# Will this change to a Trainium2 kernel pass its check?

The kernel runs 3 model parts in a row (pe, gru, lumina) on the 8 cores of one Trainium2 chip. It is written with Tile and Bass and kept as a source tree under src/, which a build step joins into one file. The check builds it, runs it in the instruction-level simulator with the race detector on, and compares the outputs with a reference. The source before the change passes.

## The change

~~~diff
--- a/src/common/banks.py
+++ b/src/common/banks.py
@@ -38,9 +38,9 @@
     ("mean", (3, 4), "l_qkv", "l_qkv", ()),
     ("l_v", (6, 7), "l_qkv", "l_qkv", ()),
     ("l_score", (0, 1, 2), "l_att", "l_att", ()),
-    ("l_max", (3, 4, 5), "l_att", "l_att", ()),
+    ("l_max", (3, 4, 6), "l_att", "l_att", ()),
     ("l_out", (3, 4, 5), "l_att", "l_att", ("l_max",)),
-    ("l_row", (6, 7), "l_att", "l_att", ()),
+    ("l_row", (7, 2), "l_att", "l_att", ("l_score",)),
     ("warm_att", (7,), "l_att", "l_att", ("l_row",)),
     ("early", (7,), "l_att", "l_att", ("l_row", "warm_att")),
     ("part", (0, 1, 2, 6), "l_wo", "l_wo", ()),
--- a/src/lumina/attention.py
+++ b/src/lumina/attention.py
@@ -2,7 +2,7 @@
 from src.common.names import ACT, AXIS, P
 from src.lumina.config import HEADS, SCALE, TILES, TOKENS
 BANKS_MAX, BANKS_ROW, BANKS_SCORE, BANKS_OUT = (banks.of(n) for n in ("l_max", "l_row", "l_score", "l_out"))
-def run(k, turns, v, beside, idle):
+def run(k, turns, v, beside, idle, spare):
     nc, sb = k.nc, k.sb
     maxima, rows, probs, done = {}, {}, {}, {}
     turns[2].hold(k.pe)
@@ -17,6 +17,7 @@
     for h in range(HEADS):
         copier = (k.act, k.act, k.dve)[h]
         rows[h] = copier, softmax.max_rows(k, sb.l_m2[:, 2 * h : 2 * h + 2], maxima[h], TILES, ring, sb.l_qa[64:65, h], copier)
+    spare()
     for h in range(HEADS):
         ps = sb.bank(BANKS_SCORE[h])
         k.pe.after(*rows[h])
--- a/src/lumina/layer.py
+++ b/src/lumina/layer.py
@@ -19,8 +19,8 @@
         self.turn = enter.spread_angles(k, self.batch)
     def make(self):
         self.mark = self.turn()
-def weigh_heads(k, turns, v, early):
-    mixed = attention.run(k, turns, v, early.seed, early.make)
+def weigh_heads(k, turns, v, early, spare):
+    mixed = attention.run(k, turns, v, early.seed, early.make, spare)
     early.keep()
     output.partials(k, mixed)
 def middle(k, x, idle, fill):
--- a/src/lumina/plan.py
+++ b/src/lumina/plan.py
@@ -70,7 +70,7 @@
 AFTER_TRUNK = ("l_recv", "l_h2all", "l_rsall", "l_u", "l_bgu", "l_PT", "l_lnr", "l_rl", "l_m2", "l_send", "l_x2", "l_x2b", "l_c", "l_sq2", "l_rstd", "l_h2", "l_hid", "l_sg", "l_y", "l_yn", "g_yT")
 def trunk_use(rows):
     return [row[0] for row in rows if row[0] not in AFTER_TRUNK]
-HEADS_USE = ("k_mats", "k_minus", "pe_y0", "g_hT", "g_w_o", "g_b_o", "g_yT", "l_qa", "l_ka", "l_va", "l_m2", "l_PT", "l_lnr", "l_rl", "l_mix", "l_w_o", "l_send", "l_recv")
+HEADS_USE = ("k_mats", "k_minus", "v_cols", "pe_x2", "pe_y0", "g_hT", "g_w_o", "g_b_o", "g_yT", "l_qa", "l_ka", "l_va", "l_m2", "l_PT", "l_lnr", "l_rl", "l_mix", "l_w_o", "l_send", "l_recv")
 MIDDLE_USE = ("k_mats", "k_eps", "v_cols", "w_dn_last", "pe_hid", "pe_x2", "pe_y0", "pe_y0n", "g_yT", "g_y1", "l_mod", "l_g2", "l_recv", "l_x2", "l_xT", "l_x2b", "l_c", "l_sq2", "l_rstd", "l_h2", "l_h2all", "l_rsall", "l_w_gate", "l_w_up", "l_sh2", "l_bgu")
 TAIL_USE = (
     "k_mats", "l_mod", "l_recv", "l_x2", "l_h2all", "l_rsall", "l_u", "l_bgu", "l_w_gate", "l_w_up", "l_w_down", "l_sg", "l_hid", "l_send", "l_y", "l_yn",
--- a/src/schedule.py
+++ b/src/schedule.py
@@ -41,10 +41,9 @@
         wide_rows, narrow_rows = (0, sb.pe_y0n[:, 0, 0:768], (k.act, wide)), (8, sb.pe_y0n[0:32, 1, 0:768], (k.act, narrow))
         k.x.to_first([y0.pieces(k, wide_rows, narrow_rows), y1.pieces(k, (4, sb.g_y1[0:32, 1], (k.act, last)))])
         turns, v = project.run(k, folded, angles.mark, ones, seventh.some)
-        mlp.output_chunk(k, y, 7, seventh.ps, seventh.mark)
     early = gru.Early(k, g)
     with passage(k, "heads", plan.HEADS_USE):
-        lumina.weigh_heads(k, turns, v, early)
+        lumina.weigh_heads(k, turns, v, early, lambda: mlp.output_chunk(k, y, 7, seventh.ps, seventh.mark))
     shifted = []
     def send_early():
         free = (k.act, k.act.n), (k.dve, k.dve.n)
~~~

## Review

The change moves PSUM bank assignments for l_max and l_row and delays mlp.output_chunk into the heads passage. How does src/common/banks.py assign banks, and which tensors share banks 2, 5, 6 and 7?

~~~text
$ cat -n src/common/banks.py | sed -n '1,80p'
1	from src.common.stages import STAGES
2	ROWS = (
3	    ("tile", (0, 1), "start", "qkv", ()),
4	    ("q", (2,), "start", "qkv", ()),
5	    ("k", (3,), "start", "qkv", ()),
6	    ("pair", (4, 5), "start", "qkv", ()),
7	    ("v", (6,), "start", "qkv", ()),
8	    ("spare", (7,), "start", "qkv", ()),
9	    ("max", (0, 1, 2), "att", "att", ()),
10	    ("max_first", (1, 2, 3, 4), "att", "att", ("max",)),
11	    ("score", (3, 4, 5), "att", "att", ("max_first",)),
12	    ("out", (6, 7), "att", "att", ()),
13	    ("mod", (5,), "att", "att", ("score",)),
14	    ("own", (1, 2), "att", "att", ("max", "max_first")),
15	    ("wo0", (0,), "att", "att", ("max",)),
16	    ("norm0", (1, 2), "att", "att", ("max", "max_first", "own")),
17	    ("wo1", (0,), "wo", "wo", ()),
18	    ("norm1", (1, 2), "wo", "wo", ()),
19	    ("up0", (3, 4, 0, 1), "wo", "up", ("wo1", "norm1")),
20	    ("wo2", (5,), "wo", "wo", ()),
21	    ("norm2", (6, 7), "wo", "wo", ()),
22	    ("up", (2, 5, 6, 7), "up", "up", ()),
23	    ("down", (0, 1, 2, 3), "down", "down", ()),
24	    ("rows0", (4, 7), "gru_out", "gru_out", ()),
25	    ("gate_rx", (0, 1), "gru", "gru", ()),
26	    ("gate_z", (2, 3), "gru", "gru", ()),
27	    ("gate_h", (4,), "gru", "gru", ()),
28	    ("state", (5, 6), "down", "gru", ()),
29	    ("warm_gru", (7,), "gru", "gru", ()),
30	    ("shift", (7, 3), "gru", "gru", ("gate_z", "warm_gru")),
31	    ("angles", (1,), "gru", "gru", ("gate_rx",)),
32	    ("late", (1, 3), "gru", "gru_out", ("gate_rx", "gate_z", "shift", "angles")),
33	    ("norm_x", (0, 2), "gru_out", "l_in", ()),
34	    ("rows1_late", (5,), "gru_out", "l_in", ()),
35	    ("down_last", (5,), "l_in", "l_qkv", ("rows1_late",)),
36	    ("warm_in", (3,), "l_in", "l_in", ()),
37	    ("pack", (0, 1, 2), "l_qkv", "l_qkv", ()),
38	    ("mean", (3, 4), "l_qkv", "l_qkv", ()),
39	    ("l_v", (6, 7), "l_qkv", "l_qkv", ()),
40	    ("l_score", (0, 1, 2), "l_att", "l_att", ()),
41	    ("l_max", (3, 4, 5), "l_att", "l_att", ()),
42	    ("l_out", (3, 4, 5), "l_att", "l_att", ("l_max",)),
43	    ("l_row", (6, 7), "l_att", "l_att", ()),
44	    ("warm_att", (7,), "l_att", "l_att", ("l_row",)),
45	    ("early", (7,), "l_att", "l_att", ("l_row", "warm_att")),
46	    ("part", (0, 1, 2, 6), "l_wo", "l_wo", ()),
47	    ("sum", (7, 0), "l_wo", "l_wo", ("part",)),
48	    ("rows1_early", (2,), "l_wo", "l_wo", ("part",)),
49	    ("l_norm", (3, 4), "l_wo", "l_wo", ()),
50	    ("warm_wo2", (5,), "l_wo", "l_wo", ()),
51	    ("down_late", (5,), "l_wo", "l_wo", ("warm_wo2",)),
52	    ("shift2", (6,), "l_wo", "l_wo", ("part",)),
53	    ("rows0_late", (6,), "l_wo", "l_wo", ("part", "shift2")),
54	    ("gate", (0, 2), "l_ff", "l_ff", ()),
55	    ("gated", (1, 6), "l_ff", "l_ff", ()),
56	    ("part2", (3, 4, 5, 7), "l_down", "l_down", ()),
57	    ("sum2", (0, 6), "l_down", "l_down", ()),
58	    ("rows2", (1, 2, 3, 4), "l_down", "l_down", ("part2",)),
59	)
60	def checked(rows):
61	    stage, table = STAGES.index, {}
62	    for i, (name, banks, first, last, _) in enumerate(rows):
63	        for other, others, a, b, _ in rows[:i]:
64	            meet = stage(first) <= stage(b) and stage(a) <= stage(last) and set(banks) & set(others)
65	            assert not meet or other in rows[i][4], (other, name)
66	        table[name] = banks
67	    return table
68	TABLE = checked(ROWS)
69	def of(name):
70	    banks = TABLE[name]
71	    return banks[0] if len(banks) == 1 else banks
~~~

The assertion at lines 60-67 still accepts the new rows: l_row (7, 2) meets l_score (0, 1, 2) and lists it, and l_max (3, 4, 6) meets l_out, which lists it. down_last keeps bank 5, declared up to l_qkv, while l_out also uses bank 5. In what order does attention.py write banks 2, 5, 6 and 7, and where does spare() fall?

~~~text
$ cat -n src/lumina/attention.py | sed -n '1,70p'
1	from src.common import banks, softmax
2	from src.common.names import ACT, AXIS, P
3	from src.lumina.config import HEADS, SCALE, TILES, TOKENS
4	BANKS_MAX, BANKS_ROW, BANKS_SCORE, BANKS_OUT = (banks.of(n) for n in ("l_max", "l_row", "l_score", "l_out"))
5	def run(k, turns, v, beside, idle):
6	    nc, sb = k.nc, k.sb
7	    maxima, rows, probs, done = {}, {}, {}, {}
8	    turns[2].hold(k.pe)
9	    k.pe.after(k.act, v)
10	    for h in range(HEADS):
11	        ps = sb.bank(BANKS_MAX[h])
12	        for t in range(TILES):
13	            inst = nc.tensor.matmul(ps[:, t * TOKENS : (t + 1) * TOKENS], lhsT=sb.l_qa[:, h, t * P : (t + 1) * P], rhs=sb.l_ka[:, h], start=True, stop=True)
14	        k.dve.after(k.pe, k.pe.mark(inst))
15	        maxima[h] = k.dve.mark(nc.vector.reduce_max(out=sb.l_m2[:, 2 * h : 2 * h + 2], in_=ps.rearrange("p (t n) -> p t n", t=TILES), axis=AXIS.X))
16	    ring = softmax.Pass(BANKS_ROW)
17	    for h in range(HEADS):
18	        copier = (k.act, k.act, k.dve)[h]
19	        rows[h] = copier, softmax.max_rows(k, sb.l_m2[:, 2 * h : 2 * h + 2], maxima[h], TILES, ring, sb.l_qa[64:65, h], copier)
20	    for h in range(HEADS):
21	        ps = sb.bank(BANKS_SCORE[h])
22	        k.pe.after(*rows[h])
23	        for t in range(TILES):
24	            inst = nc.tensor.matmul(ps[:, t * TOKENS : (t + 1) * TOKENS], lhsT=sb.l_ka[:, h, t * P : (t + 1) * P], rhs=sb.l_qa[:, h], start=True, stop=True)
25	        k.act.after(k.pe, k.pe.mark(inst))
26	        probs[h] = k.act.mark(nc.scalar.activation(out=sb.l_PT[:, h].rearrange("p t n -> p (t n)"), in_=ps, func=ACT.Exp, scale=SCALE))
27	    for h in range(HEADS):
28	        k.pe.after(k.dve, maxima[h])
29	        beside(h)
30	        for t in range(TILES):
31	            done[h] = softmax.value_unit(k, sb.bank(BANKS_OUT[h])[:, 0:TOKENS], sb.l_va[:, t, h], sb.l_PT[:, h, t], probs[h], t == 0, t == TILES - 1)
32	    idle()
33	    mixed = {}
34	    for group in ((0, 1), (2,)):
35	        slot = group[0] // 2
36	        for h in group:
37	            mine, sums = softmax.halves(h == 1)
38	            k.act.after(k.pe, done[h])
39	            inst = softmax.log(k, sb.l_lnr[mine, slot], sb.bank(BANKS_OUT[h])[sums, 0:TOKENS])
40	        k.act.chain(inst)
41	        rows = slice(0, 64 * len(group))
42	        k.dve.after(k.act, k.act.mark(softmax.inverse(k, sb.l_rl[rows, slot], sb.l_lnr[rows, slot])))
43	        for h in group:
44	            mine = softmax.halves(h == 1)[0]
45	            k.dve.after(k.pe, done[h])
46	            mixed[h] = k.dve.mark(nc.vector.tensor_mul(sb.l_mix[mine, h // 2], sb.bank(BANKS_OUT[h])[mine, 0:TOKENS], sb.l_rl[mine, slot]))
47	    return mixed
~~~

Where does src/schedule.py place the seventh chunk around the heads passage?

~~~text
$ cat -n src/schedule.py | sed -n '1,80p'
1	from concourse import mybir
2	from src.common import banks, tables
3	from src.common.results import Rows
4	from src.common.sections import passage
5	from src.common.warm import warm
6	from src.gru import layer as gru
7	from src.gru.output import rows as rows_of
8	from src.lumina import enter, fold, plan, project
9	from src.lumina import layer as lumina
10	from src.lumina import mlp as mlp_of_lumina
11	from src.pe import layer as pe
12	from src.pe import mlp
13	def run(k):
14	    with k.tc.manual_schedule(engines={mybir.EngineType.SP}):
15	        stages(k)
16	def stages(k):
17	    sb = k.sb
18	    y0, y0_last, y1 = Rows(k, "y0", 10, 768), Rows(k, "y0_last", 10, 256), Rows(k, "y1", 6, 768)
19	    y2 = [Rows(k, "y2a", 2, 768), Rows(k, "y2b", 2, 768)]
20	    with passage(k, "trunk", plan.trunk_use(sb.rows), (), (y0, y1)):
21	        y, entry, angles = pe.run(k)
22	        angles.spread(k)
23	        ones, folded, y0_rows = enter.blank(k), fold.Fold(k), mlp.RowsOf(k, y, banks.of("rows0"))
24	        weights = lumina.Late(k)
25	        g, late = gru.run(k, entry, weights.beside, folded, angles.make)
26	        x, free = enter.norm_and_send(k, g, late, lambda: y0_rows.turn(range(3)))
27	        weights.behind()
28	        folded.scale()
29	        folded.weights()
30	        last = rows_of(k, sb.l_xT[:, 0:6], (k.dve, x), banks.of("rows1_late"), sb.g_y1[:, 1], k.act)
31	        y0_rows.turn(range(3, 6))
32	        wide, narrow = y0_rows.copy(slice(0, 768))
33	        for line, mark in free:
34	            k.pe.after(line, mark)
35	        project.seed(k, folded, (0,))
36	        seventh = mlp.LateChunk(k, 7, banks.of("down_last"), [(k.act, last)])
37	        k.pe.after(k.act, narrow)
38	        project.seed(k, folded, (1,))
39	        enter.blank_rows(k)
40	        k.x.arrived(k.pool, "nall")
41	        wide_rows, narrow_rows = (0, sb.pe_y0n[:, 0, 0:768], (k.act, wide)), (8, sb.pe_y0n[0:32, 1, 0:768], (k.act, narrow))
42	        k.x.to_first([y0.pieces(k, wide_rows, narrow_rows), y1.pieces(k, (4, sb.g_y1[0:32, 1], (k.act, last)))])
43	        turns, v = project.run(k, folded, angles.mark, ones, seventh.some)
44	        mlp.output_chunk(k, y, 7, seventh.ps, seventh.mark)
45	    early = gru.Early(k, g)
46	    with passage(k, "heads", plan.HEADS_USE):
47	        lumina.weigh_heads(k, turns, v, early)
48	    shifted = []
49	    def send_early():
50	        free = (k.act, k.act.n), (k.dve, k.dve.n)
51	        mark = early.rows()
52	        shifted.append(mlp_of_lumina.shift_columns(k, free))
53	        k.x.arrived(k.pool, "att1")
54	        k.x.to_first([y1.pieces(k, (0, sb.g_y1[0:64, 0], mark))])
55	    with passage(k, "middle", plan.MIDDLE_USE, (y0, y1), (y0_last,)):
56	        sixth = mlp.LateChunk(k, 6, banks.of("down_late"))
57	        x2 = lumina.middle(k, x, send_early, sixth.some)
58	        mlp.output_chunk(k, y, 6, sixth.ps, sixth.mark)
59	        wide, narrow = mlp.late_rows(k, y, banks.of("rows0_late"))
60	        warm(k, banks.of("warm_wo2"), 5)
61	        k.x.arrived(k.pool, "h2b")
62	        y0_last.spread(k, (0, sb.pe_y0n[:, 0, 768:1024], (k.act, wide)), (8, sb.pe_y0n[0:32, 1, 768:1024], (k.act, narrow)))
63	        for out in (y0, y1):
64	            out.arrived(k, k.sp)
65	        k.x.arrived(k.sp, "h2b")
66	        tables.use(k, tables.SILU)
67	    y0.store(k, k.outs[0], slice(0, 768), (k.nc.sync,) * 2)
68	    y1.store(k, k.outs[1])
69	    with passage(k, "wide", (), (y0_last,)):
70	        y0_last.arrived(k, k.sp)
71	    y0_last.store(k, k.outs[0], slice(768, 1024))
72	    with passage(k, "tail", plan.TAIL_USE, y2[:1], y2[1:]):
73	        mlp_of_lumina.run(k, x2, shifted[0], lambda part, rows, *ready: k.x.to_first([y2[part].pieces(k, (0, rows, *ready))]))
74	        k.x.departed(k.pool, k.x.so_far())
75	        y2[0].arrived(k, k.sp)
76	    y2[0].store(k, k.outs[2], slice(0, 768))
77	    with passage(k, "last", (), y2[1:]):
78	        y2[1].arrived(k, k.sp)
79	    y2[1].store(k, k.outs[2], slice(768, 1536), (k.nc.sync, k.nc.scalar))
~~~

attention.py line 31 writes bank 5 for head 2 as l_out, with waits at line 28 (maxima) and on probs[h]; schedule.py line 44 reads the seventh chunk from bank 5 before the heads passage in the unchanged code, and v_cols, pe_x2 users remain open. Where are output_chunk, LateChunk, hold and the PSUM helpers defined and used?

~~~text
$ grep -rnE 'output_chunk|LateChunk|def hold|def max_rows|def value_unit|class Pass|def passage|def turn|def weigh_heads|\.hold\(|pe_x2|v_cols|def mark|def after|def chain' src
src/pe/first.py:28:    def turn(self, t):
src/pe/norm.py:30:def turn(k, s, t, banks, spare, idle):
src/pe/output.py:24:            self.mark = k.dve.mark(nc.vector.tensor_tensor(out=sb.pe_x2e[:, rows], in0=ps, in1=bias, op=ALU.add))
src/pe/output.py:30:        self.x = sb.pe_x2e[:, :, self.cols]
src/pe/output.py:32:            self.c, self.xb, sq, rs, self.h2 = sb.pe_c0[:, :, :], sb.pe_x2b0[:, :, :], sb.pe_sq0[:, :, :], sb.pe_rs0[:, :, :], sb.pe_h2a[:, :, :]
src/pe/output.py:35:            self.c, self.xb, sq, rs, self.h2 = c[:, :, :], sb.pe_x2b[:, :, late], sb.pe_sq[:, :, late], sb.pe_rstd[:, :, late], sb.pe_h2[:, :, late]
src/pe/layer.py:45:    def after_maxes():
src/pe/mlp.py:50:    k.x2_moved = k.pool.mark(k.nc.gpsimd.tensor_add(k.sb.pe_x2[:, :, cols], k.sb.pe_x2e[:, :, cols], bias))
src/pe/mlp.py:51:def output_chunk(k, y, m, ps, mark):
src/pe/mlp.py:55:            out=k.sb.pe_y0[:, m], in0=ps, scalar=vectors.col(k, "pe_ls_m", m), in1=k.sb.pe_x2[:, m], op0=ALU.mult, op1=ALU.add
src/pe/mlp.py:72:        output_chunk(k, y, m, ps, k.pe.mark(inst))
src/pe/mlp.py:76:class LateChunk:
src/pe/mlp.py:95:    def turn(self, chunks):
src/pe/project.py:75:        before.hold(k.pe)
src/pe/plan.py:36:    ("pe_x2e", W_QKV, (P, 8, 160), F32, "att", "up"),
src/pe/plan.py:37:    ("pe_x2", A0, (P, 8, 160), F32, "up", "l_wo"),
src/pe/plan.py:39:    ("pe_x2b0", A0 + 27328, (P, 8, FIRST), BF, "att", "att"),
src/pe/plan.py:43:    ("pe_x2b", A0 + 5120, (P, 8, 96), BF, "wo", "wo"),
src/pe/attention.py:82:def turn(k, s, j):
src/pe/attention.py:88:def turned(k, j, t):
src/pe/attention.py:105:        p.turns[0, which].hold(k.pe)
src/pe/attention.py:111:        p.turns[i, 1].hold(k.pe)
src/gru/state.py:8:def turn_part(k, part, matrix, parity, first, last):
src/gru/state.py:33:def turn(k, g, s, zh, new, between):
src/schedule.py:36:        seventh = mlp.LateChunk(k, 7, banks.of("down_last"), [(k.act, last)])
src/schedule.py:44:        mlp.output_chunk(k, y, 7, seventh.ps, seventh.mark)
src/schedule.py:56:        sixth = mlp.LateChunk(k, 6, banks.of("down_late"))
src/schedule.py:58:        mlp.output_chunk(k, y, 6, sixth.ps, sixth.mark)
src/common/sections.py:3:def passage(k, name, uses, rows=(), sends=()):
src/common/lines.py:7:    def mark(self, inst):
src/common/lines.py:11:    def chain(self, inst):
src/common/lines.py:15:    def after(self, line, value):
src/common/rope.py:14:    def turn(self, k, jobs, spread):
src/common/rope.py:32:    def hold(self, line):
src/common/vectors.py:17:    ("v_cols", 2048, (P, P), F32, "start", "end"),
src/common/vectors.py:31:    return k.sb.v_cols[:, at + i : at + i + count]
src/common/vectors.py:49:def turn(k, batch, bank):
src/common/vectors.py:55:    k.pool.after(k.act, k.act.mark(nc.scalar.copy(sb.v_cols[:, 0:n], ps)))
src/common/softmax.py:2:class Pass:
src/common/softmax.py:21:def max_rows(k, m, mark, count, ring, q_row, copier):
(45 lines in all)
~~~

attention.py line 30-31 leaves the bank 5 write to softmax.value_unit, whose waits are still unread. Which marks do max_rows, Pass and value_unit wait on, and which banks does the ring give heads 0, 1 and 2?

~~~text
$ cat -n src/common/softmax.py | sed -n '1,80p'
1	from src.common.names import ACT, AXIS, P
2	class Pass:
3	    def __init__(self, banks):
4	        self.banks, self.count, self.written, self.read = banks, 0, {}, {}
5	    def take(self, k):
6	        u = self.count
7	        self.count += 1
8	        if u >= len(self.banks):
9	            k.pe.after(*self.read[u - len(self.banks)])
10	        return u, self.banks[u % len(self.banks)]
11	def max_unit(k, ring, q, keys, k0, n, out):
12	    nc = k.nc
13	    u, bank = ring.take(k)
14	    ps = k.sb.bank(bank, -(-n // 512))
15	    for at in range(0, n, 512):
16	        m = min(512, n - at)
17	        inst = nc.tensor.matmul(ps[:, at : at + m], lhsT=q, rhs=keys[:, k0 + at : k0 + at + m], start=True, stop=True)
18	    ring.written[u] = k.pe.mark(inst)
19	    k.dve.after(k.pe, ring.written[u])
20	    ring.read[u] = (k.dve, k.dve.mark(nc.vector.reduce_max(out=out, in_=ps[:, 0:n], axis=AXIS.X)))
21	def max_rows(k, m, mark, count, ring, q_row, copier):
22	    nc = k.nc
23	    u, bank = ring.take(k)
24	    ps = k.sb.bank(bank)[:, 0 : count * P]
25	    k.pe.after(k.dve, mark)
26	    for i in range(count):
27	        lhs = m[:, i : i + 1].broadcast_to([P, P])
28	        inst = nc.tensor.matmul(ps[:, i * P : (i + 1) * P], lhsT=lhs, rhs=k.sb.k_minus[:, :], start=True, stop=True)
29	    ring.written[u] = k.pe.mark(inst)
30	    copier.after(k.pe, ring.written[u])
31	    copy = nc.scalar.copy if copier is k.act else nc.vector.tensor_copy
32	    ring.read[u] = (copier, copier.mark(copy(q_row, ps[64:65])))
33	    return ring.read[u][1]
34	def score_unit(k, ring, q, keys, n, scale, probs, probs_free):
35	    nc = k.nc
36	    u, bank = ring.take(k)
37	    ps = k.sb.bank(bank)[:, 0 : len(keys) * n].rearrange("p (t n) -> p t n", n=n)
38	    for t, tile in enumerate(keys):
39	        inst = nc.tensor.matmul(ps[:, t], lhsT=tile, rhs=q, start=True, stop=True)
40	    ring.written[u] = k.pe.mark(inst)
41	    k.act.after(k.pe, ring.written[u])
42	    k.act.after(*probs_free)
43	    ring.read[u] = (k.act, k.act.mark(nc.scalar.activation(out=probs, in_=ps, func=ACT.Exp, scale=scale)))
44	    return ring.read[u][1]
45	def value_unit(k, out, values, probs, probs_mark, first, last):
46	    k.pe.after(k.act, probs_mark)
47	    return k.pe.mark(k.nc.tensor.matmul(out, lhsT=values, rhs=probs, start=first, stop=last))
48	def weigh_unit(k, out, values, probs, mark, first, last):
49	    k.pe.after(k.act, mark)
50	    for t in range(out.shape[1]):
51	        inst = k.nc.tensor.matmul(out[:, t], lhsT=probs[:, t * P : (t + 1) * P], rhs=values, start=first and t == 0, stop=last, skip_group_check=True)
52	    return inst
53	def halves(odd):
54	    return (slice(64, 128), slice(0, 64)) if odd else (slice(0, 64), slice(64, 128))
55	def log(k, out, sums):
56	    return k.nc.scalar.activation(out=out, in_=sums, func=ACT.Ln)
57	def inverse(k, out, logs):
58	    return k.nc.scalar.activation(out=out, in_=logs, func=ACT.Exp, scale=-1.0)
~~~

The lines read so far do not show the engine that reads bank 5 in output_chunk. What does src/pe/mlp.py do in output_chunk, and on which engine?

~~~text
$ cat -n src/pe/mlp.py | sed -n '1,80p'
1	from src.common import banks, vectors
2	from src.common.names import ACT, ALU, P
3	from src.pe.config import FIRST, HIDDEN, KC, OWN
4	from src.pe.plan import DN_COLS
5	HC = HIDDEN // P
6	BANKS, BANKS_FIRST, BANKS_DOWN = banks.of("up"), banks.of("up0"), banks.of("down")
7	NOW = DN_COLS // P
8	def gelu(k, j, cols, ps):
9	    return k.nc.scalar.activation(out=k.sb.pe_hid[:, j, cols], in_=ps, func=ACT.Gelu_apprx_tanh, bias=vectors.col(k, "pe_b_up", j), scale=1.0)
10	def product(k, j, c, out, rhs, start):
11	    if j % 4 == 0 and c == 0:
12	        k.stream.wait(k.pe, f"w_up{j // 4}")
13	    w = k.sb.w_up[:, j // 4, c, (j % 4) * P : (j % 4 + 1) * P]
14	    return k.nc.tensor.matmul(out, lhsT=w, rhs=rhs[:, c], start=start, stop=(c == KC - 1), skip_group_check=True)
15	def first_outs(k, part):
16	    ps, each = k.sb.bank(BANKS_FIRST[part]), HC // 4
17	    return [(each * part + i, ps[:, i * FIRST : (i + 1) * FIRST]) for i in range(each)]
18	def first_part(k, part, ready):
19	    for pair in ready:
20	        k.pe.after(*pair)
21	    for i, (j, out) in enumerate(first_outs(k, part)):
22	        for c in range(KC):
23	            inst = product(k, j, c, out, k.sb.pe_h2a, i + c == 0)
24	    return k.pe.mark(inst)
25	def up(k, ready, parts):
26	    nc, sb = k.nc, k.sb
27	    act, early = {}, [(part, *out) for part in range(4) for out in first_outs(k, part)]
28	    def take_early():
29	        part, j, out = early.pop(0)
30	        k.act.after(k.pe, parts[part])
31	        gelu(k, j, slice(0, FIRST), out)
32	    for _ in range(HC // 4):
33	        take_early()
34	    k.pe.after(*ready)
35	    for j in range(HC):
36	        ps = sb.bank(BANKS[j % 4])[:, 0 : OWN - FIRST]
37	        k.pe.after(k.act, act.get(j - 4))
38	        for c in range(KC):
39	            inst = product(k, j, c, ps, sb.pe_h2, c == 0)
40	        k.act.after(k.pe, k.pe.mark(inst))
41	        act[j] = k.act.mark(gelu(k, j, slice(FIRST, OWN), ps))
42	        if early:
43	            take_early()
44	        if j % 4 == 3:
45	            k.up_done[j // 4] = k.pe.n
46	    return act
47	def move_residual(k, mark, cols):
48	    k.pool.after(k.dve, mark)
49	    bias = k.sb.v_bdls[:, :].unsqueeze(2).broadcast_to([P, KC, cols.stop - cols.start])
50	    k.x2_moved = k.pool.mark(k.nc.gpsimd.tensor_add(k.sb.pe_x2[:, :, cols], k.sb.pe_x2e[:, :, cols], bias))
51	def output_chunk(k, y, m, ps, mark):
52	    k.dve.after(k.pe, mark)
53	    y[m] = k.dve.mark(
54	        k.nc.vector.scalar_tensor_tensor(
55	            out=k.sb.pe_y0[:, m], in0=ps, scalar=vectors.col(k, "pe_ls_m", m), in1=k.sb.pe_x2[:, m], op0=ALU.mult, op1=ALU.add
56	        )
57	    )
58	def down(k, act, follow):
59	    nc, sb = k.nc, k.sb
60	    y = {}
61	    k.dve.after(k.pool, k.x2_moved)
62	    for m in range(NOW):
63	        ps = sb.bank(BANKS_DOWN[m % 4])[:, 0:OWN]
64	        k.pe.after(k.act, act[HC // 2])
65	        k.pe.after(k.dve, y.get(m - 4))
66	        for j in range(HC):
67	            if m == 0:
68	                k.pe.after(k.act, act[j])
69	                if j % 4 == 0:
70	                    k.stream.wait(k.pe, f"w_dn{j // 4}")
71	            inst = nc.tensor.matmul(ps, lhsT=sb.w_dn[:, j, m * P : (m + 1) * P], rhs=sb.pe_hid[:, j], start=(j == 0), stop=(j == HC - 1))
72	        output_chunk(k, y, m, ps, k.pe.mark(inst))
73	        follow(m, y[m])
74	    k.down_done = k.pe.n
75	    return y
76	class LateChunk:
77	    def __init__(self, k, m, bank, free=()):
78	        self.k, self.free, self.next = k, free, 0
79	        self.ps, self.cols = k.sb.bank(bank)[:, 0:OWN], slice((m - NOW) * P, (m - NOW + 1) * P)
80	    def some(self, count=HC):
~~~

The turns objects and v that reach attention.py have not been read. In src/lumina/project.py, who last reads banks 0, 1, 2, 6 and 7 before the heads passage?

~~~text
$ cat -n src/lumina/project.py | sed -n '1,80p'
1	from src.common import banks, consts, norm, rope, vectors
2	from src.common.names import ACT, ALU, P
3	from src.lumina.config import EPS, TOKENS, XC
4	BANKS, BANKS_MEAN, BANKS_V = banks.of("pack"), banks.of("mean"), banks.of("l_v")
5	def packs(k):
6	    sb, low, high = k.sb, slice(0, 64), slice(64, 128)
7	    return (
8	        ("lumina_gq", [(low, sb.l_qa[0:64, 0], k.act), (high, sb.l_qa[0:64, 1], k.act)]),
9	        ("lumina_gqk", [(low, sb.l_qa[0:64, 2], k.act), (high, sb.l_ka[0:64, 0], k.act)]),
10	        ("lumina_gk", [(low, sb.l_ka[0:64, 1], k.act), (high, sb.l_ka[0:64, 2], k.dve)]),
11	    )
12	def seed(k, fold, tiles):
13	    for i in range(3) if 0 in tiles else ():
14	        fold.seed(k.sb.bank(BANKS[i])[:, 0:TOKENS], i * P, P, True)
15	    for t in tiles:
16	        fold.seed(k.sb.bank(BANKS_V[t])[:, 0:192], 384, 192, False)
17	def product(k, i, fold):
18	    nc, sb = k.nc, k.sb
19	    ps = sb.bank(BANKS[i])[:, 0:TOKENS]
20	    for c in range(XC):
21	        k.pe.after(k.dve, fold.folded[0, c])
22	        inst = nc.tensor.matmul(ps, lhsT=sb.l_w_qkv[:, c, i * P : (i + 1) * P], rhs=sb.l_nall[:, :, c], start=False, stop=(c == XC - 1), skip_group_check=True)
23	    raw = k.pe.mark(inst)
24	    k.act.after(k.pe, raw)
25	    return raw, k.act.mark(nc.scalar.activation(out=sb.l_sq[:, i], in_=ps, func=ACT.Square))
26	def head_norm(k, i, raw, square, gain):
27	    nc, sb = k.nc, k.sb
28	    ms = sb.bank(BANKS_MEAN[i % 2])[:, 0:TOKENS]
29	    k.pe.after(k.act, square)
30	    mean = k.pe.mark(nc.tensor.matmul(ms, lhsT=sb.k_head[:, :], rhs=sb.l_sq[:, i], start=True, stop=True))
31	    m = norm.root(k, BANKS_MEAN[i % 2], TOKENS, mean, 1, consts.eps(k, EPS), sb.l_ln[:, i], sb.l_rs[:, i])
32	    k.dve.after(k.pe, raw)
33	    k.dve.after(k.act, m)
34	    return k.dve.mark(nc.vector.scalar_tensor_tensor(out=sb.l_qg[:, i], in0=sb.bank(BANKS[i])[:, 0:TOKENS], scalar=vectors.col(k, gain), in1=sb.l_rs[:, i], op0=ALU.mult, op1=ALU.mult))
35	def values(k, fold, t):
36	    nc, sb = k.nc, k.sb
37	    ps = sb.bank(BANKS_V[t])[:, 0:192]
38	    for c in range(XC):
39	        k.pe.after(k.dve, fold.folded[1, c])
40	        for i in range(4):
41	            rows = ps[32 * i : 32 * i + 32]
42	            inst = nc.tensor.matmul(rows, lhsT=sb.l_nall[:, 4 * t + i, c], rhs=sb.l_w_qkv[:, c, 384:576], start=False, stop=(c == XC - 1), skip_group_check=True)
43	    return k.pe.mark(inst)
44	def keep_values(k, t, mark):
45	    nc, sb = k.nc, k.sb
46	    ps = sb.bank(BANKS_V[t])[:, 0:192]
47	    k.act.after(k.pe, mark)
48	    for head in range(3):
49	        at = 64 * (head % 2)
50	        inst = nc.scalar.copy(sb.l_va[:, t, head, at : at + 64], ps[:, 64 * head : 64 * head + 64])
51	    return k.act.mark(inst)
52	def turn(k, i, mark):
53	    return rope.add(k, mark, BANKS[i], TOKENS, k.sb.l_t1[:, i], k.sb.l_t2[:, i], packs(k)[i][1])
54	def angled(k, i, normed):
55	    sb = k.sb
56	    return rope.products(k, sb.l_qg[:, i], (k.dve, normed), sb.l_cosT[:, :], sb.l_sinT[:, :], sb.l_t1[:, i], sb.l_t2[:, i], None)
57	def run(k, fold, tables, ones, fill):
58	    gains = [gain for gain, _ in packs(k)]
59	    k.dve.after(k.act, tables)
60	    k.act.after(k.pool, ones)
61	    k.x.arrived(k.pe, "nall")
62	    raws, squares, marks, turns = {}, {}, {}, {}
63	    for i in range(2):
64	        raws[i], squares[i] = product(k, i, fold)
65	    marks[0] = angled(k, 0, head_norm(k, 0, raws[0], squares[0], gains[0]))
66	    raws[2], squares[2] = product(k, 2, fold)
67	    marks[1] = angled(k, 1, head_norm(k, 1, raws[1], squares[1], gains[1]))
68	    v0 = values(k, fold, 0)
69	    marks[2] = angled(k, 2, head_norm(k, 2, raws[2], squares[2], gains[2]))
70	    v1 = values(k, fold, 1)
71	    turns[0] = turn(k, 0, marks[0])
72	    fill(8)
73	    turns[1] = turn(k, 1, marks[1])
74	    keep_values(k, 0, v0)
75	    fill(10)
76	    turns[2] = turn(k, 2, marks[2])
77	    fill(14)
78	    return turns, keep_values(k, 1, v1)
~~~

softmax.value_unit waits on the Act mark probs[h] alone, and output_chunk reads ps on DVE with no mark that attention.py passes on. Bank 5 under head 2 is thus the main open hazard. How do the waits of src/common/lines.py work, and are they strictly cumulative?

~~~text
$ cat -n src/common/lines.py | sed -n '1,60p'
1	class Line:
2	    def __init__(self, tc, engine, name):
3	        self.e, self.name = engine, name
4	        self.sem = tc.alloc_semaphore(f"line_{name}")
5	        self.n = 0
6	        self.seen = {}
7	    def mark(self, inst):
8	        inst.then_inc(self.sem, 1)
9	        self.n += 1
10	        return self.n
11	    def chain(self, inst):
12	        value = self.mark(inst)
13	        self.after(self, value)
14	        return value
15	    def after(self, line, value):
16	        if value and self.seen.get(line.name, 0) < value:
17	            self.e.wait_ge(line.sem, value)
18	            self.seen[line.name] = value
19	class Batch:
20	    def __init__(self, tc, name):
21	        self.name, self.sem, self.n = name, tc.alloc_semaphore(f"batch_{name}"), 0
22	    def load(self, engine, out, in_):
23	        engine.dma_start(out=out, in_=in_).then_inc(self.sem, 16)
24	        self.n += 16
25	        return self
26	    def done(self, line):
27	        if line.seen.get(self.name, 0) < self.n:
28	            line.e.wait_ge(self.sem, self.n)
29	            line.seen[self.name] = self.n
~~~

lines.py lines 15-18 emit no wait for an empty value or for one already covered by seen; a PE wait covers DVE work up to the given mark. pe_x2 and v_cols are declared past l_att. weigh_heads passes early.seed and early.make as beside and idle, which are unread. In src/gru/layer.py, do Early.seed, make or keep make PE wait on DVE before attention.py line 31 for head 2?

~~~text
$ cat -n src/gru/layer.py | sed -n '20,60p'
20	    def chunk(self, c, mark):
21	        if c == 0:
22	            state.first(self.k, self.g, self.small, self.blank)
23	        self.last = mark
24	def run(k, entry, start, fold, angles):
25	    g, late = entry.g, output.Output(k, 2, 1, banks.of("late"))
26	    def seed():
27	        k.pe.after(k.act, fold.rows)
28	        warm(k, banks.of("warm_gru"), 2)
29	        late.seed()
30	    def beside(parts):
31	        return lambda: [part() for part in parts]
32	    fills = {3: (fold.scale, fold.scale), 4: (fold.scale, fold.scale), 5: (fold.scale, fold.keep_shift)}
33	    steps.run(k, g, entry.last, {0: start, 4: beside((angles, fold.shift)), 5: seed}, fills)
34	    tables.use(k, tables.ATTENTION)
35	    return g, late
36	class Early:
37	    def __init__(self, k, g):
38	        self.k, self.g, self.part = k, g, output.Output(k, 0, 2, (banks.of("early"),))
39	    def seed(self, i):
40	        self.part.seed((i,))
41	    def make(self):
42	        self.made = self.part.add(self.g, 0)
43	    def keep(self):
44	        k = self.k
45	        k.act.after(k.pe, self.made)
46	        self.kept = k.act.mark(k.nc.scalar.copy(k.sb.g_yT[:, :, :], self.part.banks[0]))
47	    def rows(self):
48	        k = self.k
49	        return k.act, output.rows(k, k.sb.g_yT[:, :, :], (k.act, self.kept), banks.of("rows1_early"), k.sb.g_y1[:, 0], k.act)
~~~

gru/layer.py line 38 builds Early's part with output.Output on bank 7, and the seed and product bodies are unread. Which waits and which engine does src/gru/output.py give each of them?

~~~text
$ cat -n src/gru/output.py | sed -n '1,50p'
1	from src.common.names import P
2	from src.gru.config import FIRST_BLOCK, KC, SEQ
3	PAIR = 2 * SEQ
4	class Output:
5	    def __init__(self, k, first, pairs, banks):
6	        self.k, self.first, self.pairs, self.n, self.each = k, first, pairs, PAIR * pairs, KC // len(banks)
7	        self.banks = [k.sb.bank(bank)[:, 0 : self.each * self.n].rearrange("p (m t) -> p m t", t=self.n) for bank in banks]
8	    def seed(self, parts=(0, 1)):
9	        k, sb, x0 = self.k, self.k.sb, SEQ * FIRST_BLOCK + PAIR * self.first
10	        chunk = [self.banks[m // self.each][:, m % self.each] for m in range(KC)]
11	        for m in range(KC) if 0 in parts else ():
12	            rhs = sb.pe_y0[:, m, x0 : x0 + self.n]
13	            k.nc.tensor.matmul(chunk[m], lhsT=sb.k_ident[:, :], rhs=rhs, start=m % self.each == 0, stop=False, skip_group_check=True)
14	        for m in range(KC) if 1 in parts else ():
15	            lhs = sb.g_b_o[:, m * P : (m + 1) * P]
16	            k.nc.tensor.matmul(chunk[m], lhsT=lhs, rhs=sb.k_ones[0:1, 0 : self.n], start=False, stop=False, skip_group_check=True)
17	        for i in range(8):
18	            k.stream.wait(k.pe, f"g_w_o{i}")
19	    def add(self, g, i):
20	        k, sb = self.k, self.k.sb
21	        last = 2 * (self.first + self.pairs)
22	        for chunks, line, marks in ((range(4), k.act, g.heads), (range(4, KC), k.dve, g.tails)):
23	            k.pe.after(line, marks[last])
24	            for m in range(self.each):
25	                at = (self.each * i + m) * P
26	                for c in chunks:
27	                    lhs = sb.g_w_o[:, c, at : at + P]
28	                    inst = self.product(i, m, lhs, c)
29	        return k.pe.mark(inst)
30	    def product(self, i, m, lhs, c):
31	        at = 64 * self.first + 48
32	        rhs = self.k.sb.g_hT[:, c].rearrange("p s b -> p (s b)")[:, at : at + 64 * self.pairs - 32]
33	        if self.pairs == 2:
34	            rhs = self.k.sb.g_hT[:, c, 1:5].rearrange("p (i s) b -> p i (s b)", i=2)[:, :, 16:48]
35	        return self.k.nc.tensor.matmul(self.banks[i][:, m], lhsT=lhs, rhs=rhs, start=False, stop=c == KC - 1, skip_group_check=True)
36	def rows(k, x, mark, bank, out, line):
37	    n = x.shape[2]
38	    ps = k.sb.bank_bf(bank)[0:n, 0 : KC * P]
39	    k.pe.after(*mark)
40	    for m in range(KC):
41	        inst = k.nc.tensor.transpose(ps[:, m * P : (m + 1) * P], x[:, m], k.sb.k_ident[:, :])
42	    line.after(k.pe, k.pe.mark(inst))
43	    return line.mark((k.nc.scalar.copy if line is k.act else k.nc.vector.tensor_copy)(out[0:n], ps))
~~~

gru/output.py lines 11-18 show that seed(2) writes nothing and waits only on stream entries, so no PE wait on the DVE mark of the chunk read has been seen before l_out head 2. attention.py line 28 waits on maxima, and seed(2) reaches k.stream.wait at gru/output.py line 18. Where is stream.wait defined?

~~~text
$ grep -rnE 'def (wait|push|pieces)|wait_ge|"g_w_o|g_w_o\{' src
src/gru/output.py:18:            k.stream.wait(k.pe, f"g_w_o{i}")
src/gru/plan.py:8:    ("g_w_o", W0 + 55296, (P, 6, 768), BF, "down", "l_wo"),
src/gru/load.py:13:    return [(key, [(out, in_)]) for key, out, in_ in by_unit("g_w_o", k.sb.g_w_o, k.ins["gru_w_o"])]
src/common/lines.py:17:            self.e.wait_ge(line.sem, value)
src/common/lines.py:28:            line.e.wait_ge(self.sem, self.n)
src/common/stream.py:8:    def push(self, key, out, in_, free=(), most=LANES):
src/common/stream.py:17:    def pieces(self, key, parts, free=(), most=LANES):
src/common/stream.py:25:    def wait(self, line, key):
src/common/stream.py:33:            line.e.wait_ge(self.sems[lane], value)
src/common/results.py:8:    def pieces(self, k, *pieces):
src/common/exchange.py:42:            line.e.wait_ge(sem, value)
src/common/exchange.py:47:            line.e.wait_ge(sem, value)
src/common/exchange.py:54:                line.e.wait_ge(sem, count)
src/lumina/plan.py:73:HEADS_USE = ("k_mats", "k_minus", "pe_y0", "g_hT", "g_w_o", "g_b_o", "g_yT", "l_qa", "l_ka", "l_va", "l_m2", "l_PT", "l_lnr", "l_rl", "l_mix", "l_w_o", "l_send", "l_recv")
~~~

In src/common/stream.py, does wait use only DMA lanes, or could it carry an ordering with DVE?

~~~text
$ cat -n src/common/stream.py | sed -n '1,45p'
1	LANES = 6
2	class Stream:
3	    def __init__(self, tc, sp):
4	        self.sp = sp
5	        self.sems = [tc.alloc_semaphore(f"stream_{i}") for i in range(LANES)]
6	        self.count = 0
7	        self.at = {}
8	    def push(self, key, out, in_, free=(), most=LANES):
9	        i, lane = self.count, self.count % LANES
10	        if i >= most:
11	            self.arrived(self.sp, i - most)
12	        for line, mark in free:
13	            self.sp.after(line, mark)
14	        self.sp.e.dma_start(out=out, in_=in_).then_inc(self.sems[lane], 16)
15	        self.at[key] = i
16	        self.count += 1
17	    def pieces(self, key, parts, free=(), most=LANES):
18	        for i, (out, in_) in enumerate(parts):
19	            self.push((key, i), out, in_, free, most)
20	        self.at[key] = self.count - 1, len(parts)
21	    def each(self, loads, most, chunks, free=()):
22	        for key, out, in_ in loads:
23	            parts = [(out[:, i : i + chunks], in_[:, i : i + chunks]) for i in range(0, out.shape[1], chunks)]
24	            self.pieces(key, parts, free, most)
25	    def wait(self, line, key):
26	        last, count = self.at[key] if isinstance(self.at[key], tuple) else (self.at[key], 1)
27	        for i in range(max(last - count + 1, last - LANES + 1), last + 1):
28	            self.arrived(line, i)
29	    def arrived(self, line, i):
30	        lane, value = i % LANES, 16 * (i // LANES + 1)
31	        name = f"stream_{lane}"
32	        if line.seen.get(name, 0) < value:
33	            line.e.wait_ge(self.sems[lane], value)
34	            line.seen[name] = value
~~~

stream.py lines 25-34 make PE wait on DMA lane counts, whose loads wait on marks taken when the push was written; no stream wait in the head loop stands for the new DVE read.

## Verdict

1. The change moves the DVE read of bank 5 (pe/mlp.py line 54, from schedule.py line 44) into the heads passage, after the row copies. l_max head 2 moves to bank 6 and l_row head 1 to bank 2. Before, the read was inside trunk.
2. Bank 6: keep_values reads l_v on Act; attention.py line 9 makes PE wait for v, a later Act mark than that of bank 6. Closed.
3. Bank 2: line 22 waits for rows[1] before the scores of head 2. Bank 7: Pass.take waits for the copy of head 0, and rows[2] precedes early.seed. Closed.
4. pe_x2 lives until l_wo, v_cols until end. Closed. banks.py's assertion accepts the rows; it lists down_last only until l_qkv.
5. Bank 5 weighs most: l_out head 2 is written at attention.py line 31. PE's DVE waits are maxima[2] and rows[2], both marks before the chunk's. probs[2] is an Act mark, and Act waits only on PE at line 25. seed(2) makes stream waits only. Nothing orders the DVE read before this PE write. The likely report is a conflict on bank 5, a data race.

Forecast: data race.

## The check

~~~text
tile_stack_pe_gru_lumina.py: 47 modules, 2384 lines
E   concourse.bass_interp.WorkerRaceCondition: Worker process crashed during simulation: 1 (exit code 1), 2 (exit code 1), 3 (exit code 1), 4 (exit code 1), 5 (exit code 1), 6 (exit code 1), 7 (exit code 1), 8 (exit code 1)
E   Worker 1 raised bass_rust.PsumBankConflict: PSUM bank conflict (core 0): PE WRITE(psum_banks) and the earlier DVE READ(psum_banks) both use PSUM bank 5, partitions 0-31, and nothing orders them: the earlier instruction is DVE instruction #247 and engine PE is only synchronized with DVE instructions through #246. Two engines may not access one 2048-byte PSUM bank within the same 32-partition quadrant at the same time, reads included and whether or not their bytes overlap (here partitions 0-127 on DVE and 0-127 on PE): the bank is one single-ported RAM per partition and the hardware does not arbitrate. On trn2 the NEFF runs to completion and NRT reports TRAINIUM_NC_ERROR_TYPE_PSUM_COLLISION (NRT_EXEC_COMPLETED_WITH_ERR, code 1004), a colliding read can return corrupted data and a colliding Activation or DVE write is mostly dropped; measured for every pairing of a PE write, an Activation read or write and a DVE read or write in one block, clean across quadrants and across banks. Order the two with a semaphore wait, or put them on different banks. (neuron-cc's scheduler fences such p
E   Prior Instruction I-5158 : DVE TensorScalarPtr out=[dt.bfloat16@timed_kernel/pe_y0_153_set+1120:[[1280, 128], [1, 160]]] in=[dt.float32@psum_banks_set+2560:[[4096, 128], [1, 160]], dt.float32@timed_kernel/v_cols_100_set+47:[[128, 128], [1, 1]], dt.float32@timed_kernel/pe_x2_140_set+1120:[[1280, 128], [1, 160]]] op0=AluOpType.mult reverse0=False op1=AluOpType.add reverse1=False apply_transpose=False is_tensor_scalar_addr=False is_scalar_tensor_tensor=True is_tensor_tensor_scan=False negate_second_output=False  update:S[line_dve]++1 layer=timed_kernel
E   Current Instruction I-5192 :  PE Matmult wait:S[line_act]>=197 out=[dt.float32@psum_banks_set+2560:[[4096, 128], [1, 256]]] in=[dt.bfloat16@timed_kernel/l_PT_216_set+1024:[[1536, 128], [1, 256]], dt.bfloat16@timed_kernel/l_va_215_set+256:[[768, 128], [1, 128]]] start_tensor_calc=True stop_tensor_calc=False tile_size=(128, 128) tile_position=(0, 0)  update:S[line_pe]++1 layer=timed_kernel
E   Prior READ AP: PhysicalAccessPattern(ap=[[4096, 128], [1, 160]], offset=2560, dtype=dt.float32, dynamic_ap_info=None, memref='psum_banks', memsetref='psum_banks_set', shape_register=None, bass_ap=None)
E   Current WRITE AP: PhysicalAccessPattern(ap=[[4096, 128], [1, 256]], offset=2560, dtype=dt.float32, dynamic_ap_info=None, memref='psum_banks', memsetref='psum_banks_set', shape_register=None, bass_ap=None)
E   Prior Instruction Traceback:
E     File "test_sim_stack_pe_gru_lumina.py", line 1161, in test_tile_stack_pe_gru_lumina
E       _rtest()
E     File "test_sim_stack_pe_gru_lumina.py", line 867, in test_tile_stack_pe_gru_lumina
E       _ret = tile_stack_pe_gru_lumina_kernel(tc, ins, outs)
E     File "src/main.py:35, in tile_stack_pe_gru_lumina_kernel
E       schedule__run(k)
E     File "src/schedule.py:15, in schedule__run
E       schedule__stages(k)
E     File "src/schedule.py:46, in schedule__stages
E       lumina_layer__weigh_heads(k, turns, v, early, lambda: pe_mlp__output_chunk(k, y, 7, seventh.ps, seventh.mark))
E     File "src/lumina/layer.py:23, in lumina_layer__weigh_heads
E       mixed = lumina_attention__run(k, turns, v, early.seed, early.make, spare)
E     File "src/lumina/attention.py:20, in lumina_attention__run
E       spare()
E     File "src/schedule.py:46, in <lambda>
E       lumina_layer__weigh_heads(k, turns, v, early, lambda: pe_mlp__output_chunk(k, y, 7, seventh.ps, seventh.mark))
E     File "src/pe/mlp.py:54, in pe_mlp__output_chunk
E       k.nc.vector.scalar_tensor_tensor(
E   Current Instruction Traceback:
E     File "test_sim_stack_pe_gru_lumina.py", line 1161, in test_tile_stack_pe_gru_lumina
E       _rtest()
E     File "test_sim_stack_pe_gru_lumina.py", line 867, in test_tile_stack_pe_gru_lumina
E       _ret = tile_stack_pe_gru_lumina_kernel(tc, ins, outs)
E     File "src/main.py:35, in tile_stack_pe_gru_lumina_kernel
E       schedule__run(k)
E     File "src/schedule.py:15, in schedule__run
E       schedule__stages(k)
E     File "src/schedule.py:46, in schedule__stages
E       lumina_layer__weigh_heads(k, turns, v, early, lambda: pe_mlp__output_chunk(k, y, 7, seventh.ps, seventh.mark))
E     File "src/lumina/layer.py:23, in lumina_layer__weigh_heads
E       mixed = lumina_attention__run(k, turns, v, early.seed, early.make, spare)
E     File "src/lumina/attention.py:32, in lumina_attention__run
E       done[h] = common_softmax__value_unit(k, sb.bank(lumina_attention__BANKS_OUT[h])[:, 0:lumina_config__TOKENS], sb.l_va[:, t, h], sb.l_PT[:, h, t], probs[h], t == 0, t == lumina_config__TILES - 1)
E     File "src/common/softmax.py:47, in common_softmax__value_unit
E       return k.pe.mark(k.nc.tensor.matmul(out, lhsT=values, rhs=probs, start=first, stop=last))
E   (The other workers' errors are in this exception's `raised`, and on stderr.)
1 failed
~~~

## Finding the cause

PsumBankConflict on bank 5: DVE instruction #247, the scalar_tensor_tensor of output_chunk (src/pe/mlp.py line 54), reads the seventh chunk from bank 5; PE's matmul in value_unit (src/common/softmax.py line 47, from src/lumina/attention.py line 32) writes l_out of head 2 there, synchronized with DVE only through #246. The change's spare() at attention.py line 20 emits the read after the row copies. PE's last DVE wait before that matmul is for rows[2], at line 23, a mark before the read; the call at line 29 asks for the still earlier maxima[2] and adds no wait, and value_unit waits for Act's probs[2]. Before the change the read belonged to trunk, whose end came between it and the heads passage's writes.

~~~diff
--- a/src/lumina/attention.py
+++ b/src/lumina/attention.py
@@ -18,6 +18,7 @@
         copier = (k.act, k.act, k.dve)[h]
         rows[h] = copier, softmax.max_rows(k, sb.l_m2[:, 2 * h : 2 * h + 2], maxima[h], TILES, ring, sb.l_qa[64:65, h], copier)
     spare()
+    spared = k.dve.n
     for h in range(HEADS):
         ps = sb.bank(BANKS_SCORE[h])
         k.pe.after(*rows[h])
@@ -26,7 +27,7 @@
         k.act.after(k.pe, k.pe.mark(inst))
         probs[h] = k.act.mark(nc.scalar.activation(out=sb.l_PT[:, h].rearrange("p t n -> p (t n)"), in_=ps, func=ACT.Exp, scale=SCALE))
     for h in range(HEADS):
-        k.pe.after(k.dve, maxima[h])
+        k.pe.after(k.dve, spared if h == HEADS - 1 else maxima[h])
         beside(h)
         for t in range(TILES):
             done[h] = softmax.value_unit(k, sb.bank(BANKS_OUT[h])[:, 0:TOKENS], sb.l_va[:, t, h], sb.l_PT[:, h, t], probs[h], t == 0, t == TILES - 1)
~~~

The check likely passes. PE waits for DVE's chunk mark before the head 2 value matmuls write bank 5; of PE, DVE's read and the DVE work queued before it need only marks made before that wait, so no cycle arises. The mark lies after maxima[2], so that wait stays covered, and the chunk still runs inside the heads passage.

~~~text
tile_stack_pe_gru_lumina.py: 47 modules, 2385 lines
Relative error of output 0 in the simulator: 2.944e-03
Relative error of output 1 in the simulator: 4.072e-03
Relative error of output 2 in the simulator: 4.547e-03
1 passed
~~~

The fix was run again with one part left out at a time (lines of the changed kernel):
- src/lumina/attention.py:21: needed; without it: E   NameError: name 'spared' is not defined
- src/lumina/attention.py:29: needed; without it: E   concourse.bass_interp.WorkerRaceCondition: Worker process crashed during simulation: 1 (exit code 1), 2 (exit code 1), 3 (exit code 1), 4 (exit code 1), 5 (exit code 1), 6 (exit code 1), 7 (exit c

## Why

The change moves output_chunk's DVE read of PSUM bank 5 (src/pe/mlp.py line 54) from the trunk passage to spare() in src/lumina/attention.py, inside the heads passage. PE later writes l_out of head 2 to that bank, but its last DVE wait before it is for rows[2], a mark before the read; maxima[2] is older still, and value_unit waits for an Act mark. The run raised PsumBankConflict: DVE instruction #247 against PE, synchronized with DVE only through #246. With k.dve.n taken after spare() and awaited by PE before the head 2 value matmuls, the check passed; without the line 29 edit it raised WorkerRaceCondition again. Here bank 5 held with the chunk's read in the passage before l_out's write, or with PE awaiting a DVE mark that covers the read, and failed with neither.

Read before the verdict: src/common/banks.py:1-80, src/lumina/attention.py:1-70, src/schedule.py:1-80, src/common/softmax.py:1-80, src/pe/mlp.py:1-80, src/lumina/project.py:1-80, src/common/lines.py:1-60, src/gru/layer.py:20-60, src/gru/output.py:1-50, src/common/stream.py:1-45.
